# Will this change to a Trainium2 kernel pass its check?

The kernel runs 3 model parts in a row (falcon3, mt5d, qwen306) on the 8 cores of one Trainium2 chip. It is written with Tile and Bass and kept as a source tree under src/, which a build step joins into one file. The check builds it, runs it in the instruction-level simulator with the race detector on, and compares the outputs with a reference. The source before the change passes.

## The change

~~~diff
--- a/src/common/exchange.py
+++ b/src/common/exchange.py
@@ -49,6 +49,8 @@
     env.exchanges.open(name, dst)
 def gather(env, name, src):
     env.exchanges.send(name, src, "repeat", "R p f -> S p R f")
+def stack(env, name, src):
+    env.exchanges.send(name, src, "repeat", "R p f -> S (R p) f")
 def collect(env, name, src):
     env.exchanges.collect(name, src)
 def spread(env, name, src):
--- a/src/common/norm.py
+++ b/src/common/norm.py
@@ -18,20 +18,4 @@
 def column_sums(env, out, parts):
     for i, part in enumerate(parts):
         env.nc.tensor.matmul(out, lhsT=env.sb["ones"][:], rhs=part, start=i == 0, stop=i == len(parts) - 1)
-def apply_norm(env, out, xg, r, K, T):
-    env.nc.vector.tensor_tensor(out, xg, r.unsqueeze(1).to_broadcast([128, K, T]), ALU.mult)
-def begin_norm(env, x, gain, K, T, tmp):
-    nc = env.nc
-    nc.scalar.activation(tmp["sq"], x, mybir.ActivationFunctionType.Square)
-    nc.vector.tensor_tensor(tmp["xg"], x, gain.unsqueeze(2).to_broadcast([128, K, T]), ALU.mult)
-def norm(env, out, K, T, width, tmp, bank):
-    ps = env.ps.tile([128, T], F32, bank, "norm")
-    column_sums(env, ps[:], [tmp["sq"][:, k, :] for k in range(K)])
-    inv_rms(env, tmp["r"], ps[:], width)
-    yield cost(K, T), 0.6 + T / 600
-    cut = K // 2 if T > 64 else K
-    for lo, hi in ((0, cut), (cut, K)):
-        if lo < hi:
-            apply_norm(env, out[:, lo:hi, :], tmp["xg"][:, lo:hi, :], tmp["r"], hi - lo, T)
-    yield 0, 0.25 + cut * T / 900
 
--- a/src/mt5d/ffn.py
+++ b/src/mt5d/ffn.py
@@ -54,9 +54,9 @@
     nc.scalar.copy(sb[f"m_y1n_{s}"][:, 0:384], nat[:, 0:3, :].rearrange("p k n -> p (k n)"))
     nc.vector.tensor_copy(sb[f"m_y1n_{s}"][:, 384:768], nat[:, 3:6, :].rearrange("p k n -> p (k n)"))
     exchange.gather(env, f"m3_{s}", sb[f"m_y1n_{s}"][:])
-    env.weaver.signal(f"m3_{s}", 6.0)
+    env.weaver.signal(f"m3_{s}", 3.5)
     yield cost(6, 128), 0
     yield f"m3_{s}"
     rows = env.outs[1].rearrange("(r p) n -> p r n", r=8)
-    nc.sync.dma_start(out=rows, in_=sb[f"m_y1all_{s}"][:])
+    nc.scalar.dma_start(out=rows, in_=sb[f"m_y1all_{s}"][:])
 
--- a/src/qwen306/attention.py
+++ b/src/qwen306/attention.py
@@ -1,33 +1,34 @@
 from concourse import mybir
 from src.common import gains
 from src.common.arena import BF16, F32
-from src.common.norm import begin_norm, inv_rms, norm
+from src.common.norm import inv_rms, inverse
 from src.common.pe import cost, mm_group, transpose
 from src.common.softmax import softmax
 from src.qwen306 import config as c
 ALU = mybir.AluOpType
 ACT = mybir.ActivationFunctionType
-def normed(env, x, gain, bank):
-    tmp = {name: env.sb["q_" + name][:] for name in ("sq", "xg", "r")}
-    begin_norm(env, x, gains.of(env, gain), c.K, c.B, tmp)
-    yield 0, 0.4
-    yield from norm(env, env.sb["q_h"][:], c.K, c.B, c.D, tmp, bank)
+def inverse_rms(env, sums):
+    inverse(env, env.sb["q_r"][:], sums, env.sb["q_sq"], c.K, c.D)
 def project(env, bank):
     nc, sb = env.nc, env.sb
-    yield "loaded:q_wv"
+    yield "folded:q_wv"
     ps = env.ps.tile([128, 512], F32, bank, "qkv")
     for i, (w, at) in enumerate((("q_wq", 0), ("q_wq", 128), ("q_wk", 0))):
-        mm_group(nc, ps[:, i * 16 : i * 16 + 16], [(sb[w][:, k, at : at + 128], sb["q_h"][:, k, :]) for k in range(c.K)])
-    mm_group(nc, ps[0:16, 128:256], [(sb["q_h"][:, k, :], sb["q_wv"][:, k, :]) for k in range(c.K)])
-    nc.scalar.activation(sb["q_sq3"][:], ps[:, 0:48], ACT.Square)
+        mm_group(nc, ps[:, i * 16 : i * 16 + 16], [(sb[w][:, k, at : at + 128], sb["q_x"][:, k, :]) for k in range(c.K)])
+        if i == 0:
+            inverse_rms(env, ps[:, 256:272])
+    mm_group(nc, ps[0:16, 128:256], [(sb["q_x"][:, k, :], sb["q_wv"][:, k, :]) for k in range(c.K)])
+    s, row = sb["q_s"], sb["q_r"][:].unsqueeze(1).to_broadcast([128, 3, c.B])
+    nc.vector.tensor_tensor(s[:].rearrange("p (i b) -> p i b", i=3), ps[:, 0:48].rearrange("p (i b) -> p i b", i=3), row, ALU.mult)
+    nc.scalar.activation(sb["q_sq3"][:], s[:], ACT.Square)
     nc.vector.tensor_copy(sb["q_vn"][:], ps[0:16, 128:256])
-    yield cost(24, 16) + cost(8, 128), 0.4
+    yield cost(32, 16) + cost(8, 128), 0.5
     sums = env.ps.tile([128, 48], F32, bank + 1, "sums")
     nc.tensor.matmul(sums[:], lhsT=sb["ones32"][:], rhs=sb["q_sq3"][:], start=True, stop=True)
     r = sb["q_r3"]
     inv_rms(env, r[:], sums[:], c.HEAD)
     for name, cols in (("qwen306_g_qn", slice(0, 32)), ("qwen306_g_kn", slice(32, 48))):
-        nc.vector.scalar_tensor_tensor(sb["q_qk"][:, cols], ps[:, cols], gains.of(env, name), r[:, cols], ALU.mult, ALU.mult)
+        nc.vector.scalar_tensor_tensor(sb["q_qk"][:, cols], s[:, cols], gains.of(env, name), r[:, cols], ALU.mult, ALU.mult)
     yield 0.3, 1.2
     turned = env.ps.tile([128, 48], F32, bank, "turned")
     nc.tensor.matmul(turned[:], lhsT=sb["q_rope"][:], rhs=sb["q_qk"][:], start=True, stop=True)
@@ -50,6 +51,8 @@
     nc.tensor.matmul(new, lhsT=sb["q_maskT"][:], rhs=sb["ident"][0 : c.B, 0 : c.B], start=False, stop=True)
     yield 2.4, 0.2
     yield from softmax(env, [(sb["q_p"][:], s[:, 0 : c.COLS], sb["q_stat"][:])], c.COLS)
+    own = sb["q_p"][:, c.PAST : c.COLS]
+    nc.vector.tensor_tensor(own, own, sb["q_r"][:], ALU.mult)
     yield "loaded:q_v3"
     pt = env.ps.tile([128, 5, 128], BF16, bank, "pt")
     for k in range(5):
--- a/src/qwen306/blocks.py
+++ b/src/qwen306/blocks.py
@@ -1,45 +1,63 @@
 from concourse import mybir
 from src.common import exchange
-from src.common.arena import BF16, F32
+from src.common.arena import F32
 from src.common.exchange import sum8
 from src.common.gate import silu_gate
-from src.common.pe import cost, mm_group, transpose
+from src.common.pe import cost, mm_group
 from src.qwen306 import config as c
-from src.qwen306.attention import normed
+from src.qwen306.attention import inverse_rms
 ALU = mybir.AluOpType
-def shared_sum(env, i, out, w, x, tiles, residual, bank):
+ACT = mybir.ActivationFunctionType
+def out_projection(env, bank):
     nc, sb = env.nc, env.sb
+    yield "loaded:q_wo"
     y = env.ps.tile([128, c.K, c.B], F32, bank, "y")
     for d in range(c.K):
-        mm_group(nc, y[:, d, :], [(w(k, d), x[:, k, :]) for k in range(tiles)])
-    nc.vector.tensor_copy(sb[f"q_send{i}"][:], y[:])
-    exchange.gather(env, f"q{i}", sb[f"q_send{i}"][:].rearrange("p k b -> p (k b)"))
-    env.weaver.signal(f"q{i}", 4.0)
-    yield cost(c.K * tiles, c.B), 0
-    yield f"q{i}"
-    total = sum8(env, sb[f"q_recv{i}"], 128, c.K * c.B, bank + 1, "qsum")
-    nc.vector.tensor_tensor(out, total[:].rearrange("p (k b) -> p k b", k=c.K), residual, ALU.add)
-    yield 0.6, 0.3
+        mm_group(nc, y[:, d, :], [(sb["q_wo"][:, k, d * 128 : d * 128 + 128], sb["q_mix"][:, k, :]) for k in range(c.G)])
+    nc.vector.tensor_copy(sb["q_send0"][:], y[:])
+    exchange.gather(env, "q0", sb["q_send0"][:].rearrange("p k b -> p (k b)"))
+    env.weaver.signal("q0", 4.0)
+    yield cost(c.K * c.G, c.B), 0
+    yield "q0"
+    total = sum8(env, sb["q_recv0"], 128, c.K * c.B, bank + 1, "qsum")
+    nc.vector.tensor_tensor(sb["q_x1"][:], total[:].rearrange("p (k b) -> p k b", k=c.K), sb["q_x"][:], ALU.add)
+    nc.scalar.activation(sb["q_sq"][:], sb["q_x1"][:], ACT.Square)
+    nc.vector.tensor_copy(sb["q_h"][:], sb["q_x1"][:])
+    yield 0.6, 0.5
 def ffn(env, bank):
     nc, sb = env.nc, env.sb
-    yield from normed(env, sb["q_x1"][:], "qwen306_g_m", bank)
-    yield "loaded:q_wu1"
-    gu = env.ps.tile([128, 6, c.B], F32, bank + 1, "gu")
+    yield "folded:q_wu1"
+    gu = env.ps.tile([128, 7, c.B], F32, bank, "gu")
     for m in range(6):
         w, cols = ("q_wg", "q_wu")[m // 3], slice((m % 3) * 128, (m % 3) * 128 + 128)
         mm_group(nc, gu[:, m, :], [(sb[f"{w}{k // 4}"][:, k % 4, cols], sb["q_h"][:, k, :]) for k in range(c.K)])
-    yield cost(48, c.B), 0.2
-    yield from silu_gate(env, sb["q_hid"][:], gu[:, 0:3, :], gu[:, 3:6, :], sb["q_th"][:], 48)
-    yield "loaded:q_wd1"
-    def down(k, d):
-        return sb[f"q_wd{d // 4}"][:, k, d % 4 * 128 : d % 4 * 128 + 128]
-    yield from shared_sum(env, 1, sb["q_y2"][:], down, sb["q_hid"], c.KH, sb["q_x1"][:], bank)
+        if m == 0:
+            inverse_rms(env, gu[:, 6, :])
+    scaled = sb["q_gu"]
+    nc.vector.tensor_tensor(scaled[:], gu[:, 0:6, :], sb["q_r"][:].unsqueeze(1).to_broadcast([128, 6, c.B]), ALU.mult)
+    yield cost(56, c.B), 0.4
+    yield from silu_gate(env, sb["q_hid"][:], scaled[:, 0:3, :], scaled[:, 3:6, :], sb["q_th"][:], 48)
 def output(env, bank):
     nc, sb = env.nc, env.sb
-    ps = env.ps.tile([c.B, c.K, 128], BF16, bank, "out")
+    yield "loaded:q_wd1"
+    send = sb["q_send1"]
+    for i, copy in enumerate((nc.vector.tensor_copy, nc.scalar.copy)):
+        y = env.ps.tile([c.B, 512], F32, bank + i, "y")
+        mm_group(nc, y[:], [(sb["q_hid"][:, k, :], sb[f"q_wd{i}"][:, k, :]) for k in range(c.KH)])
+        copy(send[:, i * 512 : i * 512 + 512], y[:])
+    exchange.stack(env, "q1", send[:])
+    env.weaver.signal("q1", 4.0)
+    yield cost(6, 512), 0
+    totals = [env.ps.tile([c.B, 512], F32, bank + i, "total") for i in range(2)]
     for k in range(c.K):
-        transpose(env, ps[:, k, :], sb["q_y2"][:, k, :])
-    nc.vector.tensor_copy(sb["q_out"][:], ps[:].rearrange("p k n -> p (k n)"))
+        out = totals[k // 4][:, k % 4 * 128 : k % 4 * 128 + 128]
+        nc.tensor.matmul(out, lhsT=sb["q_h"][:, k, :], rhs=sb["ident"][:], start=k % 4 == 0, stop=False, skip_group_check=True)
+    yield cost(8, 128), 0
+    yield "q1"
+    for i, copy in enumerate((nc.vector.tensor_copy, nc.scalar.copy)):
+        half = slice(i * 512, i * 512 + 512)
+        nc.tensor.matmul(totals[i][:], lhsT=sb["q_sum"][:], rhs=sb["q_recv1"][:, half], start=False, stop=True, skip_group_check=True)
+        copy(sb["q_out"][:, half], totals[i][:])
     nc.sync.dma_start(out=env.outs[2][:, :], in_=sb["q_out"][:])
     yield 0.6, 0
 
--- a/src/qwen306/cache.py
+++ b/src/qwen306/cache.py
@@ -14,6 +14,12 @@
         out=sb["q_maskT"][:], in_=sb["q_maskT"][:], pattern=[[-4, 4], [-1, 16], [0, 2]],
         compare_op=ALU.is_equal, fill=consts.OFF, base=0, channel_multiplier=1,
     )
+    nc.gpsimd.memset(sb["q_sum"][:], 0.0)
+    for r in range(8):
+        nc.gpsimd.affine_select(
+            out=sb["q_sum"][:], in_=sb["q_sum"][:], pattern=[[-1, c.B]], compare_op=ALU.not_equal, fill=1.0,
+            base=-c.B * r, channel_multiplier=1,
+        )
     nc.gpsimd.memset(sb["q_qb"][:], 0.0)
     nc.gpsimd.memset(sb["q_qf"][:], 0.0)
 def rope_matrix(env):
--- a/src/qwen306/plan.py
+++ b/src/qwen306/plan.py
@@ -21,9 +21,9 @@
         Buf("q_x", [128, c.K, c.B], BF16),
         Buf("q_h", [128, c.K, c.B], BF16),
         Buf("q_sq", [128, c.K, c.B], BF16),
-        Buf("q_xg", [128, c.K, c.B], F32),
         Buf("q_r", [128, c.B], F32),
         Buf("q_r3", [128, 48], F32),
+        Buf("q_s", [128, 48], F32),
         Buf("q_sq3", [128, 48], F32),
         Buf("q_qk", [128, 48], BF16),
         Buf("q_vn", [c.B, 128], BF16),
@@ -35,13 +35,16 @@
         Buf("q_pt", [128, 5, 128], BF16),
         Buf("q_mix", [128, c.G, c.B], BF16),
         Buf("q_x1", [128, c.K, c.B], F32),
+        Buf("q_gu", [128, 2 * c.KH, c.B], F32),
         Buf("q_th", [128, c.KH, c.B], F32),
         Buf("q_hid", [128, c.KH, c.B], BF16),
-        Buf("q_y2", [128, c.K, c.B], BF16),
+        Buf("q_send0", [128, c.K, c.B], BF16),
+        Buf("q_recv0", [128, 8, c.K * c.B], BF16),
+        Buf("q_sum", [128, c.B], BF16),
+        Buf("q_send1", [c.B, c.D], BF16),
+        Buf("q_recv1", [128, c.D], BF16),
         Buf("q_out", [c.B, c.D], BF16),
     ]
-    for i in range(2):
-        a += [Buf(f"q_send{i}", [128, c.K, c.B], BF16), Buf(f"q_recv{i}", [128, 8, c.K * c.B], BF16)]
     return w + a
 def loads(env):
     add, ins = env.stream.add, env.ins
--- a/src/qwen306/tasks.py
+++ b/src/qwen306/tasks.py
@@ -1,29 +1,33 @@
 from concourse import mybir
-from src.common import exchange
+from src.common import exchange, gains
 from src.common.exchange import sum8
+from src.common.norm import fold
 from src.qwen306 import attention, blocks
 from src.qwen306 import config as c
-ALU = mybir.AluOpType
+ACT = mybir.ActivationFunctionType
+def fold_gains(env):
+    for gain, k, weights in (("qwen306_g_a", 0, ("q_wq", "q_wk", "q_wv")), ("qwen306_g_m", 0, ("q_wg0", "q_wu0")), ("qwen306_g_m", 4, ("q_wg1", "q_wu1"))):
+        for w in weights:
+            yield f"loaded:{w}"
+            yield from fold(env, env.sb[w], gains.of(env, gain)[:, k:], c.K if w[-1] in "qkv" else 4)
+            env.weaver.signal(f"folded:{w}", 0.5)
 def take(env, bank):
     nc, sb = env.nc, env.sb
     total = sum8(env, sb["m_yall_s"], 128, 96, bank, "y1")[:].rearrange("p (k t) -> p k t", k=6)
     nc.vector.tensor_copy(sb["q_x"][:, 0:6, :], total)
-    nc.scalar.copy(sb["q_x"][:, 6:8, :], total[:, 0:2, :])
-    yield 0.5, 0.3
+    nc.vector.tensor_copy(sb["q_x"][:, 6:8, :], total[:, 0:2, :])
+    nc.scalar.activation(sb["q_sq"][:, 0:6, :], total, ACT.Square)
+    nc.scalar.activation(sb["q_sq"][:, 6:8, :], total[:, 0:2, :], ACT.Square)
+    yield 0.5, 0.4
 def chain(env, bank):
     yield "m2_s"
     yield from take(env, bank)
     exchange.open(env, "q0", "q_recv0")
-    yield from attention.normed(env, env.sb["q_x"][:], "qwen306_g_a", bank)
     yield from attention.project(env, bank)
     yield "keys"
     yield from attention.attend(env, bank)
     exchange.open(env, "q1", "q_recv1")
-    yield "loaded:q_wo"
-    sb = env.sb
-    def out_proj(k, d):
-        return sb["q_wo"][:, k, d * 128 : d * 128 + 128]
-    yield from blocks.shared_sum(env, 0, sb["q_x1"][:], out_proj, sb["q_mix"], c.G, sb["q_x"][:], bank)
+    yield from blocks.out_projection(env, bank)
     yield from blocks.ffn(env, bank)
     yield from blocks.output(env, bank)
 
--- a/src/schedule.py
+++ b/src/schedule.py
@@ -68,6 +68,7 @@
         ("down_a1", ffn.down_part(env, a, 1, lambda env: env.weaver.signal("shares_a"))),
         ("down_b1", ffn.down_part(env, b, 1, lambda env: env.weaver.signal("shares_b"))),
         ("loads", last_loads(env)),
+        ("fold2", q_tasks.fold_gains(env)),
         ("reduce_a", output.reduce(env, a, "m0_w", "m1_w")),
         ("qwen306", q_tasks.chain(env, 6)),
         ("memory", memory.task(env, 2)),
~~~

## Review

The files of the source tree should show where the weaver, the exchange and the load code lie. Which files exist under src?

~~~text
$ wc -l src/*
    1 src/NAME
  206 src/build.py
   54 src/common/arena.py
   27 src/common/consts.py
   46 src/common/env.py
   60 src/common/exchange.py
   30 src/common/gains.py
   27 src/common/gate.py
   36 src/common/norm.py
   14 src/common/pe.py
   12 src/common/pipeline.py
   55 src/common/rehearsal.py
   30 src/common/shards.py
   27 src/common/softmax.py
   37 src/common/stream.py
   86 src/common/weave.py
   27 src/falcon3/attention.py
   13 src/falcon3/config.py
   85 src/falcon3/ffn.py
   27 src/falcon3/oproj.py
   41 src/falcon3/output.py
  100 src/falcon3/plan.py
   55 src/falcon3/prep.py
   36 src/falcon3/qkv.py
   68 src/falcon3/tasks.py
    6 src/main.py
  142 src/mt5d/attention.py
   25 src/mt5d/config.py
   61 src/mt5d/ffn.py
   38 src/mt5d/memory.py
   73 src/mt5d/plan.py
   15 src/mt5d/prepare.py
   69 src/mt5d/tasks.py
   70 src/qwen306/attention.py
   44 src/qwen306/blocks.py
   41 src/qwen306/cache.py
    8 src/qwen306/config.py
   63 src/qwen306/plan.py
   28 src/qwen306/tasks.py
   81 src/schedule.py
 1964 total
~~~

The listing showed 40 files, with exchange.py at 60 lines. How are the semaphores and the send waits of open and gather set?

~~~text
$ cat -n src/common/exchange.py | sed -n '1,60p'
1	from concourse import mybir
2	from concourse.replica_groups import get_cc_xor_peer_info
3	from src.common.arena import F32
4	GROUPS = [list(range(8))]
5	ARMS = 128
6	class Exchanges:
7	    def __init__(self, env, cc, declared):
8	        self.env, self.cc, self.declared, self.taken, self.live = env, cc, declared, 0, {}
9	    def sem(self):
10	        self.taken += 1
11	        return self.cc.sems[self.taken - 1]
12	    def open(self, name, dst):
13	        out, word = self.env.sb[dst][:], None
14	        if dst not in self.declared:
15	            word = self.sem()
16	            self.cc.shared_outs = (*self.cc.shared_outs, out)
17	            signal = self.cc.remote_sem_update_broadcast(word, release=[out])
18	            word = (word, signal.ins.remote_sem_inc())
19	        self.live[name] = (dst, word, self.sem())
20	    def send(self, name, src, how, pattern):
21	        dst, word, data = self.live.pop(name)
22	        self.env.lend(src)
23	        cc, out = self.cc, self.env.sb[dst][:]
24	        if word is not None:
25	            cc.wait_inc(*word, block_collective=True)
26	        inc = cc.remote_dma_broadcast_einops(out, src, remote_sem=data, **{how: pattern})
27	        cc.wait_inc(data, inc, acquire=[out])
28	    def collect(self, name, src):
29	        dst, word, data = self.live.pop(name)
30	        self.env.lend(src)
31	        cc, out, arrivals = self.cc, self.env.sb[dst][:], 0
32	        cc.wait_inc(*word, block_collective=True)
33	        self.env.nc.gpsimd.tensor_copy(out[:, 0], src)
34	        for rank in range(1, 8):
35	            arrivals += get_cc_xor_peer_info(rank, rank).peer_dma_mask.bit_count()
36	        for arm in self.env.tc.SwitchCoreId([mybir.EngineType.Pool], n=ARMS):
37	            rank = arm.logical % 8
38	            if rank == 0:
39	                cc.wait_inc(data, arrivals, acquire=[out])
40	            else:
41	                to = get_cc_xor_peer_info(arm.logical, rank)
42	                cc.remote_dma(
43	                    out[:, rank], src, remote_sem=data, pid=to.peer_pid, routing_id=to.peer_routing_id,
44	                    dma_engine_mask=to.peer_dma_mask,
45	                )
46	def open(env, name, dst, only_first=False):
47	    if only_first:
48	        env.nc.gpsimd.memset(env.sb[dst][:], 0.0)
49	    env.exchanges.open(name, dst)
50	def gather(env, name, src):
51	    env.exchanges.send(name, src, "repeat", "R p f -> S p R f")
52	def collect(env, name, src):
53	    env.exchanges.collect(name, src)
54	def spread(env, name, src):
55	    env.exchanges.send(name, src, "rearrange", "R p (S f) -> S p R f")
56	def sum8(env, recv, rows, cols, bank, name="sum"):
57	    ps = env.ps.tile([rows, cols], F32, bank, name)
58	    for r in range(8):
59	        env.nc.tensor.matmul(ps[:], lhsT=env.sb["ident"][0:rows, 0:rows], rhs=recv[:, r, :], start=r == 0, stop=r == 7)
60	    return ps
~~~

Lines 12 to 27 of exchange.py answered: each open takes a data semaphore, and a ready one where the destination is not declared; send calls wait_inc on the ready one, where there is one, with block_collective=True, and on the data one with acquire=[out]. norm.py comes next, because the change imports fold and inverse from it. What do fold and inverse write, and on which engines?

~~~text
$ cat -n src/common/norm.py | sed -n '1,36p'
1	from concourse import mybir
2	from src.common.pe import cost
3	ALU = mybir.AluOpType
4	ACT = mybir.ActivationFunctionType
5	AX = mybir.AxisListType
6	F32 = mybir.dt.float32
7	def inv_rms(env, out, ssq, width):
8	    nc = env.nc
9	    nc.scalar.activation(out, ssq, ACT.Ln, bias=env.sb["eps"][:], scale=1.0 / width)
10	    nc.scalar.activation(out, out, ACT.Exp, scale=-0.5)
11	def fold(env, w, gain, K):
12	    for k in range(K):
13	        env.nc.gpsimd.tensor_scalar(w[:, k, :], w[:, k, :], gain[:, k : k + 1], None, ALU.mult)
14	        yield 0, 0.4
15	def inverse(env, r, sums, sq, K, width):
16	    column_sums(env, sums, [sq[:, k, :] for k in range(K)])
17	    inv_rms(env, r, sums, width)
18	def column_sums(env, out, parts):
19	    for i, part in enumerate(parts):
20	        env.nc.tensor.matmul(out, lhsT=env.sb["ones"][:], rhs=part, start=i == 0, stop=i == len(parts) - 1)
21	def apply_norm(env, out, xg, r, K, T):
22	    env.nc.vector.tensor_tensor(out, xg, r.unsqueeze(1).to_broadcast([128, K, T]), ALU.mult)
23	def begin_norm(env, x, gain, K, T, tmp):
24	    nc = env.nc
25	    nc.scalar.activation(tmp["sq"], x, mybir.ActivationFunctionType.Square)
26	    nc.vector.tensor_tensor(tmp["xg"], x, gain.unsqueeze(2).to_broadcast([128, K, T]), ALU.mult)
27	def norm(env, out, K, T, width, tmp, bank):
28	    ps = env.ps.tile([128, T], F32, bank, "norm")
29	    column_sums(env, ps[:], [tmp["sq"][:, k, :] for k in range(K)])
30	    inv_rms(env, tmp["r"], ps[:], width)
31	    yield cost(K, T), 0.6 + T / 600
32	    cut = K // 2 if T > 64 else K
33	    for lo, hi in ((0, cut), (cut, K)):
34	        if lo < hi:
35	            apply_norm(env, out[:, lo:hi, :], tmp["xg"][:, lo:hi, :], tmp["r"], hi - lo, T)
36	    yield 0, 0.25 + cut * T / 900
~~~

norm.py lines 7 to 20 showed fold on gpsimd in place and inverse as matmuls on ones plus Ln and Exp. How do signal and loaded names gate a task?

~~~text
$ cat -n src/common/weave.py | sed -n '1,80p'
1	from src.common.pe import warm
2	PATIENCE = 1.3
3	OP = 0.3
4	SMALL_OP = 0.22
5	SMALL = ("short", "qwen306")
6	class Weaver:
7	    def __init__(self, env, order=None):
8	        self.env, self.now, self.step, self.events, self.banks = env, 0.0, 0, {}, {}
9	        self.replay, self.order, self.log, self.born = order, [], [], 0
10	        self.free = {"vector": 0.0, "scalar": 0.0}
11	    def signal(self, name, delay=0.0):
12	        assert name not in self.events, name
13	        self.events[name] = None
14	        self._raised.append((name, delay))
15	    def spawn(self, generator):
16	        self._spawned.append(generator)
17	    def ready_at(self, task):
18	        at, need = task["at"], task["need"]
19	        if need is not None and need.startswith("bank:"):
20	            at = max(at, self.banks.get(need, 0.0))
21	        elif need is not None:
22	            when = self.events.get(need)
23	            at = float("inf") if when is None else max(at, when)
24	        return at
25	    def may_run(self, task, soon):
26	        return task["name"] in self.urgent or self.now + task["pe"] <= soon + PATIENCE
27	    def new(self, name, generator):
28	        self.born += 1
29	        return dict(id=self.born, name=name, gen=generator, at=self.now, need=None, pe=0.0)
30	    def choose(self, live):
31	        while True:
32	            soon = min((self.ready_at(t) for t in live if t["name"] in self.urgent), default=float("inf"))
33	            ready = [t for t in live if self.ready_at(t) <= self.now and self.may_run(t, soon)]
34	            if ready:
35	                return ready[0]
36	            at = min(self.ready_at(t) for t in live if self.ready_at(t) > self.now)
37	            assert at < float("inf"), f"tasks wait for ever: {[(t['name'], t['need']) for t in live]}"
38	            if self.warm[0] <= self.now <= min(at - 0.5, self.warm[1]) and self.banks.get("bank:2", 0.0) <= self.now:
39	                return None
40	            self.now = at
41	    def delay(self, task):
42	        if task["pe"] > 3.0:
43	            return 0.0
44	        late, op = 0.0, SMALL_OP if task["name"] in SMALL else OP
45	        for engine, count in self.env.counts(self.step).items():
46	            start = max(self.now, self.free[engine])
47	            self.free[engine] = start + count * op
48	            late = max(late, start - self.now)
49	        return late
50	    def run(self, tasks, urgent, warm_times):
51	        self.urgent, self.warm = urgent, warm_times
52	        live = [self.new(name, gen) for name, gen in tasks]
53	        while live:
54	            if self.replay:
55	                task = next((t for t in live if t["id"] == self.replay[len(self.order)]), None)
56	            else:
57	                task = self.choose(live)
58	            self.order.append(task and task["id"])
59	            if task is None:
60	                warm(self.env, 1, 2)
61	                self.now += 0.25
62	                continue
63	            self.advance(live, task)
64	    def advance(self, live, task):
65	        held, task["need"], self._raised, self._spawned = task["need"], None, [], []
66	        self.step += 1
67	        self.env.begin(self.step)
68	        begun = self.now
69	        said = next(task["gen"], None)
70	        done = said is None
71	        said = said or (0.0, 0.0)
72	        if isinstance(said, str):
73	            task["need"] = said
74	        else:
75	            self.now += said[0]
76	            task["pe"] = said[0]
77	            task["at"] = self.now + said[1] + self.delay(task)
78	            if held is not None and held.startswith("bank:"):
79	                self.banks[held] = task["at"]
80	        place = live.index(task)
~~~

weave.py lines 17 to 37 showed that a task waits for a signalled event. How do q_vn, the mask and the PSUM tiles use the columns?

~~~text
$ cat -n src/qwen306/attention.py | sed -n '1,70p'
1	from concourse import mybir
2	from src.common import gains
3	from src.common.arena import BF16, F32
4	from src.common.norm import begin_norm, inv_rms, norm
5	from src.common.pe import cost, mm_group, transpose
6	from src.common.softmax import softmax
7	from src.qwen306 import config as c
8	ALU = mybir.AluOpType
9	ACT = mybir.ActivationFunctionType
10	def normed(env, x, gain, bank):
11	    tmp = {name: env.sb["q_" + name][:] for name in ("sq", "xg", "r")}
12	    begin_norm(env, x, gains.of(env, gain), c.K, c.B, tmp)
13	    yield 0, 0.4
14	    yield from norm(env, env.sb["q_h"][:], c.K, c.B, c.D, tmp, bank)
15	def project(env, bank):
16	    nc, sb = env.nc, env.sb
17	    yield "loaded:q_wv"
18	    ps = env.ps.tile([128, 512], F32, bank, "qkv")
19	    for i, (w, at) in enumerate((("q_wq", 0), ("q_wq", 128), ("q_wk", 0))):
20	        mm_group(nc, ps[:, i * 16 : i * 16 + 16], [(sb[w][:, k, at : at + 128], sb["q_h"][:, k, :]) for k in range(c.K)])
21	    mm_group(nc, ps[0:16, 128:256], [(sb["q_h"][:, k, :], sb["q_wv"][:, k, :]) for k in range(c.K)])
22	    nc.scalar.activation(sb["q_sq3"][:], ps[:, 0:48], ACT.Square)
23	    nc.vector.tensor_copy(sb["q_vn"][:], ps[0:16, 128:256])
24	    yield cost(24, 16) + cost(8, 128), 0.4
25	    sums = env.ps.tile([128, 48], F32, bank + 1, "sums")
26	    nc.tensor.matmul(sums[:], lhsT=sb["ones32"][:], rhs=sb["q_sq3"][:], start=True, stop=True)
27	    r = sb["q_r3"]
28	    inv_rms(env, r[:], sums[:], c.HEAD)
29	    for name, cols in (("qwen306_g_qn", slice(0, 32)), ("qwen306_g_kn", slice(32, 48))):
30	        nc.vector.scalar_tensor_tensor(sb["q_qk"][:, cols], ps[:, cols], gains.of(env, name), r[:, cols], ALU.mult, ALU.mult)
31	    yield 0.3, 1.2
32	    turned = env.ps.tile([128, 48], F32, bank, "turned")
33	    nc.tensor.matmul(turned[:], lhsT=sb["q_rope"][:], rhs=sb["q_qk"][:], start=True, stop=True)
34	    blocks = sb["q_qb"][:].rearrange("p (c b) n -> p c b n", b=4)
35	    q = turned[:, 0:32].rearrange("p (g c b) -> p c b g", g=2, c=4)
36	    for b in range(4):
37	        nc.vector.tensor_scalar(blocks[:, :, b, 2 * b : 2 * b + 2], q[:, :, b, :], c.SCALE, None, ALU.mult)
38	    nc.scalar.copy(sb["q_kx"][:], turned[:, 32:48])
39	    full = sb["q_qf"][:, :, 0:8].rearrange("p c (b g) -> p c b g", g=2)
40	    nc.scalar.activation(full, q, ACT.Copy, scale=c.SCALE)
41	    yield 0.2, 1.2
42	def attend(env, bank):
43	    nc, sb = env.nc, env.sb
44	    s = env.ps.tile([128, 1024], F32, bank, "s")
45	    for b in range(c.B):
46	        rows = slice(b // 4 * 32, b // 4 * 32 + 32)
47	        nc.tensor.matmul(s[rows, 0 : c.PAST], lhsT=sb["q_qb"][:, b, :], rhs=sb[f"q_kT{b // 8}"][:, b % 8, :], start=b % 4 == 0, stop=b % 4 == 3)
48	    new = s[:, c.PAST : c.COLS]
49	    nc.tensor.matmul(new, lhsT=sb["q_qf"][:].rearrange("p c n -> p (c n)"), rhs=sb["q_kx"][:], start=True, stop=False)
50	    nc.tensor.matmul(new, lhsT=sb["q_maskT"][:], rhs=sb["ident"][0 : c.B, 0 : c.B], start=False, stop=True)
51	    yield 2.4, 0.2
52	    yield from softmax(env, [(sb["q_p"][:], s[:, 0 : c.COLS], sb["q_stat"][:])], c.COLS)
53	    yield "loaded:q_v3"
54	    pt = env.ps.tile([128, 5, 128], BF16, bank, "pt")
55	    for k in range(5):
56	        n = 128 if k < 4 else c.B
57	        transpose(env, pt[0:n, k, :], sb["q_p"][:, k * 128 : k * 128 + n])
58	    nc.vector.tensor_copy(sb["q_pt"][:, 0:2, :], pt[:, 0:2, :])
59	    nc.scalar.copy(sb["q_pt"][:, 2:4, :], pt[:, 2:4, :])
60	    nc.vector.tensor_copy(sb["q_pt"][0 : c.B, 4, :], pt[0 : c.B, 4, :])
61	    yield 0.5, 0.5
62	    mix = env.ps.tile([128, 4, 16, 2], F32, bank + 1, "mix")
63	    nc.tensor.matmul(mix[:].rearrange("p c b g -> p (c b g)"), lhsT=sb["q_vn"][:], rhs=sb["q_pt"][0 : c.B, 4, :], start=True, stop=False)
64	    for b in range(c.B):
65	        at = b // 4 * 32 + b % 4 * 2
66	        for k in range(c.ST):
67	            last = b == c.B - 1 and k == c.ST - 1
68	            nc.tensor.matmul(mix[:, b // 4, b % 4, :], lhsT=sb[f"q_v{b // 4}"][:, b % 4, k, :], rhs=sb["q_pt"][:, k, at : at + 2], start=False, stop=last)
69	    nc.vector.tensor_copy(sb["q_mix"][:].rearrange("p g (c b) -> p c b g", c=4), mix[:, :, 0:4, :])
70	    yield 2.0, 0.3
~~~

attention.py lines 48 to 50 and 63 pair columns with q_vn rows; weave.py showed event gating. When is a loaded name signalled?

~~~text
$ cat -n src/common/stream.py | sed -n '1,37p'
1	RING = 14
2	RATE = 0.28e6
3	LATENCY = 2.5
4	PAUSE = 2.0
5	class Stream:
6	    def __init__(self, env):
7	        self.env, self.waiting, self.count, self.free_at, self.loaded = env, [], 0, 0.0, set()
8	        self.ring = [env.tc.alloc_semaphore(f"stream{i}") for i in range(RING)]
9	        self.slow = [env.tc.alloc_semaphore(f"trickle{i}") for i in range(2)]
10	    def add(self, name, source, gate="start"):
11	        self.waiting.append((name, source, gate))
12	    def open(self, gate):
13	        for name, source, g in self.waiting:
14	            if g == gate:
15	                self.issue(name, source)
16	        self.waiting = [w for w in self.waiting if w[2] != gate]
17	    def trickle(self, gate, abreast=1):
18	        self.ring, ring = self.slow[:abreast], self.ring
19	        self.open(gate)
20	        self.ring = ring
21	    def wait_for(self, name):
22	        sync = self.env.nc.sync
23	        sync.keepalive_nop([sync.lower_ap(self.env.sb[name][:])])
24	    def wait_sent(self, name):
25	        sync = self.env.nc.sync
26	        sync.clobber_nop([sync.lower_ap(self.env.sb[name][:])])
27	    def issue(self, name, source, queue=None):
28	        env = self.env
29	        self.loaded.add(name)
30	        sem = self.ring[self.count % len(self.ring)]
31	        self.count += 1
32	        tile = env.sb[name]
33	        with env.tc.tile_critical(done={(sem, 16): [tile]}):
34	            (queue or env.nc.sync).dma_start(out=tile[:], in_=source).then_inc(sem, 16)
35	        pause = 0 if len(self.ring) > 2 else PAUSE / len(self.ring)
36	        self.free_at = max(self.free_at, env.weaver.now) + env.sizes[name] * 128 / RATE + pause
37	        env.weaver.events[f"loaded:{name}"] = self.free_at + LATENCY
~~~

norm.py lines 11 to 14 run after "loaded:" events (stream.py lines 33 to 37), and project and ffn wait for the last "folded:" name of their group, so emission order holds. Among the open hazards are the start flags of the total tiles in output and the stack layout of q1. What do the chip pages say that start=True clears, one region or a whole bank?

~~~text
$ grep -rnE 'start=True|start=False|accumulat.*bank|bank.*accumulat|same bank' docs
(library or docs, not printed)
~~~

By 02-psum.md line 14, start=True clears the bits of the bank that holds its output, on each quadrant written; the totals have one start per bank, so their flags look sound. The docs grep pointed to 02-psum.md lines 166 to 187. Does that part let the late matmuls with skip_group_check add onto the same tile?

~~~text
$ cat -n docs/trainium-docs/memories/02-psum.md | sed -n '164,200p'
(library or docs, not printed)
~~~

02-psum.md line 169 says skip_group_check matmuls open no group and line 170 has a start=False matmul refused where it would add onto bytes last written through another tensor; each total adds through one tile, which closes the start-flag hazard of the totals. The stack layout stays open. Does any kernel in the library use a partition axis such as R p in a stacked destination pattern?

~~~text
$ grep -rnE '\(R p\)|\(R P\)|\(r p\)|repeat="|repeat=f?'"'"'|S \(R' lib/concourse
(library or docs, not printed)
~~~

The library grep pointed to mesh.py line 262, a rows pattern that stacks R with p. Sought in the library are the users of that rows pattern and of partition splits, and PSUM bank collisions. In which lines is a destination split over ranks by partition?

~~~text
$ grep -rnE 'MESH_ALLREDUCE_ROWS|class MultiPartitionAP|MultiPartitionAP\.|strict_dest|R p \.\.\.|PSUM_COLLISION|bank collision' lib/concourse
(library or docs, not printed)
~~~

The search answered that mesh.py lines 262 and 337 stack rows and that ap.pyi line 97 holds the split view; it pointed to race_detector.pyi line 48 for PSUM collisions. Does the detector count an Act read beside PE writes in one bank, as in project and ffn, as a race?

~~~text
$ cat -n lib/concourse/race_detector.pyi | sed -n '20,99p'
(library or docs, not printed)
~~~

race_detector.pyi lines 44 to 49 answered that two unordered engines in one bank and quadrant raise a conflict, reads included. In project the Act read of columns 256 to 272 stands between PE writes to the same tile, so that hazard is open; qwen306/attention.py lines 58 and 59, which read one pt bank from two engines in passing code, make library ordering likely. The stack layout stays open; the library grep pointed to ap.pyi line 97. Does the split view take a stacked partition axis from a plain view?

~~~text
$ cat -n lib/concourse/ap.pyi | sed -n '90,150p'
(library or docs, not printed)
~~~

ap.pyi lines 97 to 110 answered that the einops verbs take a view whose partition dimension may carry more than one axis, and a plain view is taken as it is; this makes the stack layout likely legal. Still open are the ordering within the qkv and gu banks, the SBUF capacity and the m3 store. Does the changed kernel build, run without a race and match the reference?

## Verdict

1. The change folds qwen306 gains into weights on gpsimd, scales by q_r after the projections, stacks q1 over partitions and moves the m3 store to the Act queue.
2. Fold: norm.py lines 11 to 14 run after "loaded:" events (stream.py lines 33 to 37); project and ffn wait for the last "folded:" name of their group, so emission order holds.
3. Totals: one start=True per bank clears its bits on each quadrant written (02-psum.md line 14); the flag skips the group check (line 169), and the late matmuls add onto the same tile.
4. Scaling V by q_r on the 16 new columns is exact algebra; attention.py lines 48 to 50 and 63 pair columns with q_vn rows.
5. Stack: mesh.py line 262 has the same row form and ap.pyi lines 97 to 110 allow split partitions; support in SBUF is likely, not seen.
6. The weightiest risk is Act reading sums while PE writes other columns of that bank (race_detector.pyi lines 44 to 49). Tile likely orders it, since lines 58 and 59 of attention.py pass; it stays open.
7. SBUF capacity and the Act-queue wait for m3 also stay open; neither likely fails.

Forecast: passes.

## The check

~~~text
tile_stack_falcon3_mt5d_qwen306.py: 38 modules, 1818 lines
Relative error of output 0 in the simulator: 4.513e-03
Relative error of output 1 in the simulator: 7.306e-03
Relative error of output 2 in the simulator: 7.388e-03
1 passed
~~~

## What the pass rests on

The run printed one pass with relative errors of 4.513e-03, 7.306e-03 and 7.388e-03, so the bank order, SBUF fit and stack layout held. The order most particular to the change seems to be that start is set once per bank in the totals. What do the exact lines of output in blocks.py read now?

~~~text
$ cat -n src/qwen306/blocks.py | sed -n '26,63p'
26	    yield 0.6, 0.5
27	def ffn(env, bank):
28	    nc, sb = env.nc, env.sb
29	    yield "folded:q_wu1"
30	    gu = env.ps.tile([128, 7, c.B], F32, bank, "gu")
31	    for m in range(6):
32	        w, cols = ("q_wg", "q_wu")[m // 3], slice((m % 3) * 128, (m % 3) * 128 + 128)
33	        mm_group(nc, gu[:, m, :], [(sb[f"{w}{k // 4}"][:, k % 4, cols], sb["q_h"][:, k, :]) for k in range(c.K)])
34	        if m == 0:
35	            inverse_rms(env, gu[:, 6, :])
36	    scaled = sb["q_gu"]
37	    nc.vector.tensor_tensor(scaled[:], gu[:, 0:6, :], sb["q_r"][:].unsqueeze(1).to_broadcast([128, 6, c.B]), ALU.mult)
38	    yield cost(56, c.B), 0.4
39	    yield from silu_gate(env, sb["q_hid"][:], scaled[:, 0:3, :], scaled[:, 3:6, :], sb["q_th"][:], 48)
40	def output(env, bank):
41	    nc, sb = env.nc, env.sb
42	    yield "loaded:q_wd1"
43	    send = sb["q_send1"]
44	    for i, copy in enumerate((nc.vector.tensor_copy, nc.scalar.copy)):
45	        y = env.ps.tile([c.B, 512], F32, bank + i, "y")
46	        mm_group(nc, y[:], [(sb["q_hid"][:, k, :], sb[f"q_wd{i}"][:, k, :]) for k in range(c.KH)])
47	        copy(send[:, i * 512 : i * 512 + 512], y[:])
48	    exchange.stack(env, "q1", send[:])
49	    env.weaver.signal("q1", 4.0)
50	    yield cost(6, 512), 0
51	    totals = [env.ps.tile([c.B, 512], F32, bank + i, "total") for i in range(2)]
52	    for k in range(c.K):
53	        out = totals[k // 4][:, k % 4 * 128 : k % 4 * 128 + 128]
54	        nc.tensor.matmul(out, lhsT=sb["q_h"][:, k, :], rhs=sb["ident"][:], start=k % 4 == 0, stop=False, skip_group_check=True)
55	    yield cost(8, 128), 0
56	    yield "q1"
57	    for i, copy in enumerate((nc.vector.tensor_copy, nc.scalar.copy)):
58	        half = slice(i * 512, i * 512 + 512)
59	        nc.tensor.matmul(totals[i][:], lhsT=sb["q_sum"][:], rhs=sb["q_recv1"][:, half], start=False, stop=True, skip_group_check=True)
60	        copy(sb["q_out"][:, half], totals[i][:])
61	    nc.sync.dma_start(out=env.outs[2][:, :], in_=sb["q_out"][:])
62	    yield 0.6, 0
~~~

blocks.py lines 52 to 59 answered that each totals bank takes four residual matmuls, start set on the first, and then one wide matmul with start False. With start set on all four, bits of earlier columns would be cleared. Does output 2 lose its residual when line 54 sets start every time?

Line 54 of blocks.py sets start once per bank, so the bits of the four residual slices all stay set and the wide q_sum matmul of line 59 adds the exchanged sum to the residual from q_h. A start on each slice clears the bank's bits on the quadrant that the slices share (02-psum.md line 14), leaving those of the last slice set. Line 59 should then overwrite the first three slices of each half, and the residual is lost there. Both matmuls skip the group check, so the kernel should fail in the comparison, not in the run.

~~~diff
--- a/src/qwen306/blocks.py
+++ b/src/qwen306/blocks.py
@@ -51,7 +51,7 @@
     totals = [env.ps.tile([c.B, 512], F32, bank + i, "total") for i in range(2)]
     for k in range(c.K):
         out = totals[k // 4][:, k % 4 * 128 : k % 4 * 128 + 128]
-        nc.tensor.matmul(out, lhsT=sb["q_h"][:, k, :], rhs=sb["ident"][:], start=k % 4 == 0, stop=False, skip_group_check=True)
+        nc.tensor.matmul(out, lhsT=sb["q_h"][:, k, :], rhs=sb["ident"][:], start=True, stop=False, skip_group_check=True)
     yield cost(8, 128), 0
     yield "q1"
     for i, copy in enumerate((nc.vector.tensor_copy, nc.scalar.copy)):
~~~

The kernel should build and run with no race reported; output 2 should have wrong values, far above 7.388e-03 in relative error, because six of its eight column blocks should lack the residual. Outputs 0 and 1 should stay as they were.

~~~text
tile_stack_falcon3_mt5d_qwen306.py: 38 modules, 1818 lines
Relative error of output 0 in the simulator: 4.513e-03
Relative error of output 1 in the simulator: 7.306e-03
Relative error of output 2 in the simulator: 8.428e-01
E   AssertionError: relative error 8.427646e-01 > 2e-2 in output 2
E   assert 0.8427646489179325 < 0.02
1 failed
~~~

## Why

In `output` of src/qwen306/blocks.py, four residual matmuls from `q_h` fill column slices of each `total` tile, and one wide matmul with `q_sum` then adds the sum of `q_recv1`. By 02-psum.md (lines 14 and 166), start=True clears the bank's bits on the quadrants written, and start=False overwrites where the bit is clear. Line 54 starts on the first slice alone; with start on every slice, output 2 came to 8.428e-01 against 2e-2, while outputs 0 and 1 kept their errors. The runs do not isolate the folded weights, the stacked q1, the Act reads in `qkv` and `gu`, or the m3 store. Where column slices of one bank on the same partitions still had sums to receive, start on the first matmul alone held, in `mix` of qwen306/attention.py as in `total`; start on every slice of `total` failed.

Read before the verdict: src/common/exchange.py:1-60, src/common/norm.py:1-36, src/common/weave.py:1-80, src/qwen306/attention.py:1-70, src/common/stream.py:1-37, docs/trainium-docs/memories/02-psum.md:164-200, lib/concourse/race_detector.pyi:20-99, lib/concourse/ap.pyi:90-150.
